# Will this change to a Trainium2 kernel pass its check?

The kernel runs 3 model parts in a row (gemma1b, dsv2, olmo1) on the 8 cores of one Trainium2 chip. It is written with Tile and Bass and kept as a source tree under src/, which a build step joins into one file. The check builds it, runs it in the instruction-level simulator with the race detector on, and compares the outputs with a reference. The source before the change passes.

## The change

~~~diff
--- a/src/common/stream.py
+++ b/src/common/stream.py
@@ -1,36 +1,35 @@
 class Stream:
-    DEPTH = 8
+    DEPTH, WINDOW, PIECE = 8, 4, 2048
     def __init__(self, tc):
-        self.tc, self.turn = tc, 0
+        self.tc, self.turn, self.flow = tc, 0, 0
         self.sems = [tc.alloc_semaphore(f"stream{i}") for i in range(self.DEPTH)]
+        self.flows = [tc.alloc_semaphore(f"flow{i}") for i in range(self.WINDOW)]
         self.left, self.ticks, self.need = tc.alloc_semaphore("left"), 0, 0
-    def sent(self, lanes, pause=()):
-        with lanes.section("sent", list(pause[:1])) as s:
+    def sent(self, lanes):
+        with lanes.section("sent", []) as s:
             s.pool.up(self.tc.nc.gpsimd.nop())
-            for t in pause:
-                self.tc.nc.gpsimd.wait_ge(s.pool.sem, s.pool.n)
-                s.pool.up(self.tc.nc.gpsimd.memset(t[:], 0.0))
             self.tc.nc.gpsimd.nop().then_inc(self.left, 1)
         self.ticks += 1
     def gate(self):
         self.need = self.ticks
-    def batch(self, *loads, queue=None):
-        queue = queue or self.tc.nc.sync
-        sem = self.sems[self.turn % self.DEPTH]
-        loads = list(loads)
+    def _issue(self, name, sem, queue, loads):
         tensors = list({id(load[0]): load[0] for load in loads}.values())
-        with self.tc.tile_critical(name=f"load{self.turn}", done={(sem, 16 * len(loads)): [t[:] for t in tensors]}):
+        with self.tc.tile_critical(name=name, done={(sem, 16 * len(loads)): [t[:] for t in tensors]}):
             if self.need:
                 queue.wait_ge(self.left, self.need)
                 self.need = 0
             for tensor, source, *dst in loads:
                 queue.dma_start(dst[0] if dst else tensor[:], source).then_inc(sem, 16)
+    def batch(self, *loads, queue=None):
+        self._issue(f"load{self.turn}", self.sems[self.turn % self.DEPTH], queue or self.tc.nc.sync, list(loads))
         self.turn += 1
     def run(self, batches):
         for loads in batches:
-            self.batch(*loads)
-def pieces(tensor, source, cuts, dst=None):
-    dst = tensor[:] if dst is None else dst
-    edges = [0, *cuts, source.shape[1]]
-    return [(tensor, source[:, a:z, :], dst[:, a:z, :]) for a, z in zip(edges, edges[1:])]
+            for tensor, source, *dst in loads:
+                dst = dst[0] if dst else tensor[:]
+                step = source.shape[1] if len(source.shape) < 3 else max(1, self.PIECE // (2 * source.shape[2]))
+                for at in range(0, source.shape[1], step):
+                    piece = slice(at, min(at + step, source.shape[1]))
+                    self._issue(f"flow{self.flow}", self.flows[self.flow % self.WINDOW], self.tc.nc.sync, [(tensor, source[:, piece], dst[:, piece])])
+                    self.flow += 1
 
--- a/src/dsv2/layer.py
+++ b/src/dsv2/layer.py
@@ -1,12 +1,9 @@
 from src.common.consts import ACT, ALU, gain
-from src.common.stream import pieces
 from src.dsv2.config import GEMMA_TILES as G, TILES
 def rows(env, name):
     return env.ins["dsv2_" + name].rearrange("(k p) n -> p k n", p=128)
 def attention_loads(env, m):
-    loads = {name: (w, rows(env, name)) for w, name in ((m.wkv, "w_kv"), (m.wq, "w_q"), (m.lift, "w_lift"))}
-    loads["w_o"] = pieces(m.wo, rows(env, "w_o"), (1,))
-    return loads
+    return {name: (w, rows(env, name)) for w, name in ((m.wkv, "w_kv"), (m.wq, "w_q"), (m.lift, "w_lift"), (m.wo, "w_o"))}
 def _fold(nc, s, m, c, w, k, freed, parts):
     g = lambda k: gain(c, "dsv2_g_a")[:, k : k + 1]
     if k + G < TILES:
--- a/src/schedule.py
+++ b/src/schedule.py
@@ -66,46 +66,36 @@
         r.gather(0, g.kvo[:])
         stream.sent(env.lanes)
         stream.gate()
-        lifts = g_layer.lift_loads(env, g)
-        stream.run(([wo], [lifts[0]], [lifts[1]]))
+        stream.run(([wo], *([load] for load in g_layer.lift_loads(env, g))))
         setup.fill_queries(nc, env.lanes, env.arena, env.c, t)
         setup.mask(nc, env.lanes, env.c, t)
         g_queries.run(env, g)
+        more, lowers = d_layer.attention_loads(env, d), g_layer.lower_loads(env, g)
+        stream.run(([more["w_kv"]], *lowers, [more["w_q"]]))
         g_entry.residual(env, g)
         g_scores.run(env, g)
         setup.load_rest(nc, env.ins, env.c, t)
         g_mix.run(env, g)
         r.scatter(1, g.yhead0[:])
         r.scatter(2, g.yhead1[:])
-        stream.sent(env.lanes)
-        stream.gate()
-        stream.batch(lifts[2])
+        d_ffn.prepare(env, d.gate0, d.gate1, d.up0, d.up1)
+        stream.run(([more["w_lift"]], [more["w_o"]], *([load] for load in d_layer.lift_loads(env, d))))
         g_attn_out.run(env, g)
         r.gather(3, g.h20[:])
         r.gather(4, g.h21[:])
-        stream.sent(env.lanes, [g.pause])
         r.gather(5, g.h2c[:])
         setup.fill_rest(nc, env.lanes, env.arena, env.c, t)
 def gemma_ffn(env, g, d):
-    stream = env.stream
-    stream.gate()
-    down0, down1 = g_layer.lower_loads(env, g)
-    more = d_layer.attention_loads(env, d)
-    stream.run(([more["w_kv"]], down0, down1, [more["w_q"]], [more["w_lift"]], more["w_o"]))
-    d_ffn.prepare(env, d.gate0, d.gate1, d.up0)
     d_keys.prepare(env, d)
     keys = d_layer.fold_kv(env, d, lambda i: range(3 * i - 12, 3 * i - 9) if i >= 4 else ())
     queries = d_layer.fold_q(env, d, lambda i: (i - 2,) if 2 <= i < 8 else range(6, 9) if i == 8 else ())
     g_ffn.first(env, g, keys, queries)
 def dsv2_attention(env, d, g, o):
     nc, tc, stream = env.nc, env.tc, env.stream
-    lifts = d_layer.lift_loads(env, d)
+    more = o_layer.loads(env, o)
     with Round(tc, [g.sumsa0[:], g.sumsa1[:], d.yall0[:], d.yall1[:], d.latall[:]]) as r:
         r.scatter(0, g.parta0[:])
         r.scatter(1, g.parta1[:])
-        stream.sent(env.lanes)
-        stream.gate()
-        stream.batch(lifts[0])
         g_ffn.lift_piece(env, g, 0, 4)
         nc.scalar.preload_act_table_set(LOG_EXP)
         g_fold.run(env, g, False, d.y0a)
@@ -113,25 +103,23 @@
         r.gather(3, d.y0a[:, FOLDED:, :])
         d_latent.run(env, d)
         r.gather(4, d.lat[:])
-        stream.sent(env.lanes, [g.pause])
-        stream.gate()
-        stream.run([load] for load in lifts[1:3])
         nc.scalar.preload_act_table_set(GELU)
         g_ffn.lift_piece(env, g, 4, 7, banks=(3, 4, 6))
-        d_ffn.prepare(env, d.up1)
         d_ffn.prepare_lower(env, d)
-        stream.batch(lifts[3])
+        stream.run(d_layer.lower_loads(env, d))
         nc.scalar.preload_act_table_set(LOG_EXP)
         d_queries.squares(env, d)
         d_queries.products(env, d, 0)
         d_queries.products(env, d, 1)
+        stream.run([load] for load in more["k"])
         d_queries.turn(env, d)
         d_keys.rotary(env, d)
         d_keys.run(env, d)
     env.nc.gpsimd.tensor_copy(env.c.y0t[:, :, :OWN], d.y0a[:])
     d_scores.run(env, d)
+    stream.run((more["qkv"][:1], more["qkv"][2:]))
 def dsv2_out(env, d, g, o):
-    stream = env.stream
+    stream, more = env.stream, o_layer.loads(env, o)
     with Round(env.tc, [d.sumsx[:], d.sums0[:], d.sums1[:], d.hall2a[:], d.hall2b0[:], d.hall2b1[:], g.sumsb[:]]) as r:
         d_mix.start(env, d)
         r.scatter(0, d.partx[:])
@@ -139,23 +127,19 @@
         r.scatter(1, d.part0[:])
         d_mix.products(env, d, 1)
         r.scatter(2, d.part1[:])
+        stream.run((more["qkv"][1:2],))
         g_ffn.lower_piece(env, g, 0, 4)
         d_attn_out.run(env, d, False)
         r.gather(3, d.h2a[:])
         g_ffn.lower_piece(env, g, 4, 9)
         r.scatter(6, g.partb[:])
+        stream.run((more["v"],))
         d_attn_out.run(env, d, True)
         r.gather(4, d.h2b0[:])
         r.gather(5, d.h2b1[:])
-        stream.sent(env.lanes, [g.pause, g.pause, g.pause])
         env.nc.scalar.preload_act_table_set(SILU)
         d_ffn.lift(env, d)
 def dsv2_ffn(env, d, g, o):
-    stream = env.stream
-    stream.gate()
-    stream.run(d_layer.lower_loads(env, d))
-    more = o_layer.loads(env, o)
-    stream.run((more["k"][:2], more["k"][2:]))
     env.nc.scalar.preload_act_table_set(LOG_EXP)
     g_fold.start(env, g, True)
     d_ffn.pack_more(env, d)
@@ -170,13 +154,10 @@
     into = [d.sumsa[:], o.hall[:], o.mixall[:], d.sumsb0[:], d.sumsb1[:], o.res[:], y0[:], y1[0][:], y1[1][:], o.rows[:]]
     with Round(tc, into) as r:
         r.scatter(0, d.parta[:])
-        env.stream.sent(env.lanes)
-        env.stream.gate()
-        more = o_layer.loads(env, o)
-        env.stream.run((more["qkv"][:1], more["qkv"][1:]))
         g_output.own(env, g, y0)
         r.to_rank0(6, g.nat[:48, :], g_output.place(y0))
         d_ffn.lift_piece(env, d, 3, 6)
+        env.stream.run((o_layer.loads(env, o)["wo"],))
         nc.scalar.preload_act_table_set(LOG_EXP)
         d_fold.first(env, d)
         o_cache.run(env, o, 0)
@@ -185,9 +166,6 @@
         o_entry.finish(env, o)
         r.gather(1, o.h[:])
         r.scatter(5, d.y1t[:, :, 0:6].rearrange("p (s n) t -> p s n t", s=8))
-        env.stream.sent(env.lanes)
-        env.stream.gate()
-        env.stream.run((more["v"], more["wo"]))
         o_scores.prepare(env, o)
         o_cache.run(env, o, 2)
         o_cache.run(env, o, 3)
~~~

## Review

The change replaces one-semaphore-per-batch loads in src/common/stream.py with piecewise loads over four "flow" semaphores, and moves many loads earlier in src/schedule.py. What does the unchanged src/schedule.py look like around the first of these moves?

~~~text
$ cat -n src/schedule.py | sed -n '1,80p'
1	import src.dsv2.attn_out as d_attn_out
2	import src.dsv2.ffn as d_ffn
3	import src.dsv2.fold as d_fold
4	import src.dsv2.keys as d_keys
5	import src.dsv2.latent as d_latent
6	import src.dsv2.layer as d_layer
7	import src.dsv2.mix as d_mix
8	import src.dsv2.output as d_output
9	import src.dsv2.plan as d_plan
10	import src.dsv2.queries as d_queries
11	import src.dsv2.scores as d_scores
12	import src.gemma1b.attn_out as g_attn_out
13	import src.gemma1b.entry as g_entry
14	import src.gemma1b.ffn as g_ffn
15	import src.gemma1b.fold as g_fold
16	import src.gemma1b.keys as g_keys
17	import src.gemma1b.layer as g_layer
18	import src.gemma1b.mix as g_mix
19	import src.gemma1b.output as g_output
20	import src.gemma1b.plan as g_plan
21	import src.gemma1b.queries as g_queries
22	import src.gemma1b.scores as g_scores
23	import src.olmo1.cache as o_cache
24	import src.olmo1.entry as o_entry
25	import src.olmo1.layer as o_layer
26	import src.olmo1.mix as o_mix
27	import src.olmo1.output as o_output
28	import src.olmo1.plan as o_plan
29	import src.olmo1.scores as o_scores
30	import src.olmo1.token as o_token
31	from src.common import setup
32	from src.common.consts import GELU, LOG_EXP, SILU
33	from src.common.env import Env
34	from src.common.exchange import Round, on_rank0
35	from src.dsv2.config import FOLDED, OWN, SPLIT
36	def run(tc, ins, outs, stack):
37	    env = Env(tc, ins, stack)
38	    nc = env.nc
39	    g = env.arena.lay("gemma", g_plan.TABLE)
40	    d = env.arena.lay("dsv2", d_plan.TABLE)
41	    o = env.arena.lay("olmo", o_plan.TABLE)
42	    t = setup.place(nc, env.arena)
43	    with tc.manual_schedule():
44	        gemma_attention(env, g, d, t)
45	        gemma_ffn(env, g, d)
46	        dsv2_attention(env, d, g, o)
47	        dsv2_out(env, d, g, o)
48	        dsv2_ffn(env, d, g, o)
49	        tail(env, g, d, o, outs)
50	def gemma_attention(env, g, d, t):
51	    nc, tc, stream = env.nc, env.tc, env.stream
52	    wk0, wk1, wq, wv, wo = g_layer.attention_loads(env, g)
53	    nc.scalar.preload_act_table_set(LOG_EXP)
54	    pid = nc.sync.partition_id()
55	    norm, *gains = setup.first_gains(env.ins, t)
56	    for loads in ([norm], [wk0], [wk1], gains):
57	        stream.batch(*loads, queue=nc.scalar)
58	    rows = g_entry.own_rows(env.ins, g, pid), g_entry.query_rows(env.ins, g, pid)
59	    stream.run(([rows[0]], setup.own_angles(env.ins, t, pid), [wv], [rows[1]], [wq], setup.query_angles(env.ins, env.c, t, pid)))
60	    setup.identity(nc, env.lanes, env.c, t)
61	    with Round(tc, [g.kvall[:], g.ysums0[:], g.ysums1[:], g.hall0[:], g.hall1[:], g.hallc[:]]) as r:
62	        g_entry.own(env, g, t)
63	        setup.fill_gains(nc, env.lanes, env.arena, env.c, t)
64	        setup.fill_own(nc, env.lanes, env.arena, env.c, t)
65	        g_keys.run(env, g, t)
66	        r.gather(0, g.kvo[:])
67	        stream.sent(env.lanes)
68	        stream.gate()
69	        lifts = g_layer.lift_loads(env, g)
70	        stream.run(([wo], [lifts[0]], [lifts[1]]))
71	        setup.fill_queries(nc, env.lanes, env.arena, env.c, t)
72	        setup.mask(nc, env.lanes, env.c, t)
73	        g_queries.run(env, g)
74	        g_entry.residual(env, g)
75	        g_scores.run(env, g)
76	        setup.load_rest(nc, env.ins, env.c, t)
77	        g_mix.run(env, g)
78	        r.scatter(1, g.yhead0[:])
79	        r.scatter(2, g.yhead1[:])
80	        stream.sent(env.lanes)
~~~

The lines showed three layouts (gemma, dsv2, olmo) placed by one arena. Where does each dsv2 tile lie, by offset?

~~~text
$ cat -n src/dsv2/plan.py | sed -n '1,80p'
1	from src.common.arena import BF16, CONST, F32, WEIGHT as W, WORK as A
2	TABLE = {
3	    "wkv": (W + 69312, [128, 16, 576], BF16),
4	    "wq": (W + 87744, [128, 16, 384], BF16),
5	    "wqr": (W + 100032, [128, 9, 128], BF16),
6	    "lift": (W + 104128, [128, 4, 512], BF16),
7	    "wo": (W + 108224, [128, 2, 2048], BF16),
8	    "gate0": (W + 116480, [128, 5568], BF16),
9	    "gate1": (W + 127616, [128, 5568], BF16),
10	    "up0": (W, [128, 5568], BF16),
11	    "up1": (W + 11136, [128, 5568], BF16),
12	    "down0": (W + 22272, [128, 6, 1024], BF16),
13	    "down1": (W + 34560, [128, 6, 1024], BF16),
14	    "wkr": (A + 25152, [128, 9, 128], BF16),
15	    "wtmp": (A + 39712, [128, 2, 576], F32),
16	    "y0a": (CONST + 5536, [128, 9, 32], BF16),
17	    "yall0": (W + 138752, [128, 8, 5, 32], BF16),
18	    "yall1": (W + 141312, [128, 8, 4, 32], BF16),
19	    "sqall": (W + 143360, [128, 9, 256], BF16),
20	    "rsq": (A + 53952, [128, 2], F32),
21	    "xga": (A + 13280, [128, 16, 6], F32),
22	    "xgb": (A + 13664, [128, 16, 26], F32),
23	    "sq": (A + 15328, [128, 9, 32], BF16),
24	    "sqa": (A + 15328, [128, 16, 6], BF16),
25	    "sqb": (A + 15520, [128, 16, 26], BF16),
26	    "lv": (A + 13280, [128, 4, 256], BF16),
27	    "rs": (A + 17376, [128, 32], F32),
28	    "lat": (A + 17504, [128, 5, 32], BF16),
29	    "latg": (A + 17824, [128, 4, 32], F32),
30	    "lsq": (A + 18336, [128, 4, 32], BF16),
31	    "lrs": (A + 18592, [128, 32], F32),
32	    "mixa": (A + 18720, [128, 2, 48], BF16),
33	    "mixb": (A + 18912, [128, 2, 208], BF16),
34	    "latall": (A + 29920, [128, 8, 5, 32], BF16),
35	    "q": (A + 32480, [128, 3, 256], BF16),
36	    "kn": (A + 34016, [128, 2, 256], BF16),
37	    "kr": (A + 16352, [128, 2, 256], BF16),
38	    "v": (A + 36064, [128, 2, 256], BF16),
39	    "t": (A + 47008, [128, 2, 256], F32),
40	    "kt": (A + 20736, [128, 2, 256], F32),
41	    "sm": (W + 146944, [128, 4, 256], F32),
42	    "st": (A + 53888, [128, 16], F32),
43	    "p": (W + 138752, [128, 4, 256], BF16),
44	    "inv": (W + 140800, [128, 2, 256], F32),
45	    "pt": (W + 144896, [128, 2, 2, 256], BF16),
46	    "partx": (A + 37088, [128, 8, 16, 6], BF16),
47	    "part0": (A + 38624, [128, 8, 8, 26], BF16),
48	    "part1": (A + 41952, [128, 8, 8, 26], BF16),
49	    "sumsx": (A + 22848, [128, 8, 16, 6], BF16),
50	    "sums0": (A + 24384, [128, 8, 8, 26], BF16),
51	    "sums1": (A + 27712, [128, 8, 8, 26], BF16),
52	    "x1": (A + 32480, [128, 16, 32], F32),
53	    "h2a": (A + 16352, [128, 16, 6], BF16),
54	    "h2b0": (A + 16544, [128, 8, 26], BF16),
55	    "h2b1": (A + 16960, [128, 8, 26], BF16),
56	    "hall2a": (A + 3328, [128, 8, 16, 6], BF16),
57	    "hall2b0": (A + 4864, [128, 8, 8, 26], BF16),
58	    "hall2b1": (A + 8192, [128, 8, 8, 26], BF16),
59	    "ha": (A + 17504, [128, 16, 48], BF16),
60	    "hb0": (A + 37088, [128, 8, 208], BF16),
61	    "hb1": (A + 40416, [128, 8, 208], BF16),
62	    "act": (A + 34560, [128, 3, 208], F32),
63	    "hida": (A + 19744, [128, 6, 48], BF16),
64	    "hidb": (A, [128, 6, 208], BF16),
65	    "parta": (A + 23232, [128, 8, 16, 6], BF16),
66	    "sumsa": (A + 24768, [128, 8, 16, 6], BF16),
67	    "partb0": (A + 37920, [128, 8, 8, 26], BF16),
68	    "partb1": (A + 41248, [128, 8, 8, 26], BF16),
69	    "sumsb0": (A + 44576, [128, 8, 8, 26], BF16),
70	    "sumsb1": (A + 47904, [128, 8, 8, 26], BF16),
71	    "y1t": (A + 51232, [128, 16, 32], BF16),
72	    "nat0": (A + 23232, [128, 1024], BF16),
73	    "nat1": (A + 20736, [128, 1024], BF16),
74	}
~~~

The printed schedule shows that gemma and dsv2 tiles come from separate tables of the same arena. Where does each gemma tile lie, by offset?

~~~text
$ cat -n src/gemma1b/plan.py | sed -n '1,80p'
1	from src.common.arena import BF16, CONST, F32, WEIGHT as W, WORK as A
2	TABLE = {
3	    "wk0": (W, [128, 4, 256], BF16),
4	    "wk1": (W + 2048, [128, 5, 256], BF16),
5	    "wv": (W + 4608, [128, 9, 256], BF16),
6	    "wq": (W + 9216, [128, 9, 256], BF16),
7	    "wo": (W + 13824, [128, 2, 1152], BF16),
8	    "gate": (W + 22080, [128, 9, 864], BF16),
9	    "up0": (W + 37632, [128, 4, 864], BF16),
10	    "up1": (W + 44544, [128, 5, 864], BF16),
11	    "down0": (W + 53184, [128, 7, 640], BF16),
12	    "down1": (W + 62144, [128, 7, 512], BF16),
13	    "xo": (A, [128, 1152], BF16),
14	    "xt": (A + 2304, [128, 9, 48], F32),
15	    "sq": (A + 4032, [128, 9, 48], BF16),
16	    "xg": (A + 4896, [128, 9, 48], F32),
17	    "rs": (A + 49600, [128, 48], F32),
18	    "kprod": (A + 6624, [128, 4, 48], F32),
19	    "ksq": (A + 7392, [128, 2, 48], BF16),
20	    "krs": (A + 7584, [128, 48], F32),
21	    "kvo": (A + 7776, [128, 4, 48], BF16),
22	    "kvall": (A + 8160, [128, 8, 4, 48], BF16),
23	    "xgo": (A + 11232, [128, 9, 48], BF16),
24	    "xq": (W + 69312, [128, 2, 1152], BF16),
25	    "sqq": (W + 73920, [128, 9, 192], BF16),
26	    "xgq": (A + 20544, [128, 9, 192], BF16),
27	    "vt": (A + 47008, [128, 2, 384], BF16),
28	    "v": (A + 43168, [128, 3, 256], BF16),
29	    "qprod": (A + 15168, [128, 4, 192], F32),
30	    "qsq": (A + 18240, [128, 2, 192], BF16),
31	    "rq": (A + 19008, [128, 2], F32),
32	    "rs2": (A + 19072, [128, 48], F32),
33	    "pause": (W + 79744, [128, 1024], BF16),
34	    "qt": (A + 19776, [128, 2, 192], BF16),
35	    "sm": (A + 20544, [128, 2, 384], F32),
36	    "p": (A + 23616, [128, 2, 384], BF16),
37	    "inv": (A + 25152, [128, 192], F32),
38	    "qraw": (A + 25920, [128, 2, 192], F32),
39	    "kraw": (A + 27456, [128, 2, 48], F32),
40	    "pt": (A + 28224, [128, 3, 192], BF16),
41	    "st": (A + 29376, [128, 16], F32),
42	    "mix": (A + 29440, [128, 2, 192], BF16),
43	    "yhead0": (A + 15168, [128, 8, 5, 24], BF16),
44	    "yhead1": (A + 17088, [128, 8, 4, 24], BF16),
45	    "ysums0": (A + 49792, [128, 8, 5, 24], BF16),
46	    "ysums1": (A + 51712, [128, 8, 4, 24], BF16),
47	    "t": (A + 30208, [128, 9, 48], F32),
48	    "h20": (A + 31936, [128, 5, 32], BF16),
49	    "h21": (A + 32256, [128, 4, 32], BF16),
50	    "h2c": (A + 32512, [128, 9, 16], BF16),
51	    "x1": (A + 45280, [128, 9, 32], F32),
52	    "x1b": (CONST + 1920, [128, 9, 16], F32),
53	    "hall0": (A + 32800, [128, 8, 5, 32], BF16),
54	    "hall1": (A + 35360, [128, 8, 4, 32], BF16),
55	    "hallc": (A + 37408, [128, 8, 9, 16], BF16),
56	    "act": (A, [128, 3, 256], F32),
57	    "hida": (A + 3072, [128, 7, 256], BF16),
58	    "hidb": (A + 52096, [128, 7, 128], BF16),
59	    "parta0": (A + 6912, [128, 8, 5, 32], BF16),
60	    "parta1": (A + 9472, [128, 8, 4, 32], BF16),
61	    "partb": (A, [128, 8, 9, 16], BF16),
62	    "sumsa0": (A + 20544, [128, 8, 5, 32], BF16),
63	    "sumsa1": (A + 23104, [128, 8, 4, 32], BF16),
64	    "sumsb": (A + 49792, [128, 8, 9, 16], BF16),
65	    "fold": (A + 11520, [128, 9, 32], F32),
66	    "fsq": (A + 12672, [128, 9, 32], BF16),
67	    "nat": (A + 20736, [128, 1152], BF16),
68	}
~~~

The two tables showed dsv2 up0, up1, down0 and down1 over gemma's weights from WEIGHT+0. How does the arena place tiles, and does it order overlapping ones?

~~~text
$ cat -n src/common/arena.py | sed -n '1,80p'
1	from types import SimpleNamespace
2	from concourse import mybir
3	BF16, F32 = mybir.dt.bfloat16, mybir.dt.float32
4	CONST, WORK, WEIGHT, END = 0, 7616, 61696, 212800
5	class Arena:
6	    def __init__(self, nc, stack):
7	        self.nc = nc
8	        self.base = -(-nc.sbuf_base // 64) * 64
9	        self.slab = stack.enter_context(nc.sbuf_tensor("arena", [128, END // 4], F32, align_bytes=64))
10	        assert nc.sbuf_base - self.base >= END, (nc.sbuf_base, self.base)
11	        self.banks = [stack.enter_context(nc.psum_tensor(f"bank{i}", [128, 512], F32)) for i in range(8)]
12	    def lay(self, prefix, table):
13	        out = {}
14	        for name, (at, shape, dtype) in table.items():
15	            size = 2 if dtype == BF16 else 4
16	            for n in shape[1:]:
17	                size *= n
18	            assert at % 32 == 0 and at + size <= END, (prefix, name, at, size)
19	            out[name] = self.nc.alloc_sbuf_tensor_at(f"{prefix}_{name}", shape, dtype, offset=self.base + at)
20	        return SimpleNamespace(**out)
21	def half(bank):
22	    return bank[:, :].bitcast(BF16)
~~~

The gemma and dsv2 tables put d.up1 at WEIGHT+11136 with 11136 bytes, to WEIGHT+22272, over g.gate, which begins at WEIGHT+22080. Which bytes does d_ffn.prepare write in the tile handed to it?

~~~text
$ grep -rnE . src/dsv2/ffn.py
1:from src.common import ffn
2:from src.common.consts import ACT, ALU
3:from src.dsv2.config import FIRST, HIDDEN_ROWS, OWN, SPLIT, TILES
4:TILES_ROWS = list(enumerate(HIDDEN_ROWS))
5:def prepare(env, *tensors):
6:    for t in tensors:
7:        env.nc.gpsimd.memset(t[:, 8 * 684 :], 0.0)
8:def prepare_lower(env, m):
9:    for t in (m.down0, m.down1):
10:        env.nc.gpsimd.memset(t[:, 5, :], 0.0)
11:def _lift(nc, s, m, banks, tiles, hid, moving, columns, split):
12:    return ffn.lift(
13:        nc, s, banks, tiles, TILES,
14:        *(lambda i, k, w=w: w[k // 8][:, 684 * (k % 8) + 128 * i : 684 * (k % 8) + 128 * i + 128] for w in ((m.gate0, m.gate1), (m.up0, m.up1))),
15:        moving,
16:        ACT.Silu, lambda i: m.act[:, i, :], lambda i: hid[: HIDDEN_ROWS[i], i, :], columns, split,
17:    )
18:def _lower(nc, s, m, banks, outs, hid, out, ready, columns, beside=None, halves=None, sent=()):
19:    ffn.lower(
20:        nc, s, banks, outs, 6,
21:        lambda n, k: (m.down0, m.down1)[n // SPLIT][:, k, 128 * (n % SPLIT) : 128 * (n % SPLIT) + 128],
22:        lambda k: hid[:, k, :], ready,
23:        out, columns, lambda bank: bank.rearrange("p (c t) -> p c t", c=8), halves, beside=beside, sent=sent,
24:    )
25:def lift(env, m):
26:    nc, b = env.nc, env.banks
27:    n, last_rows = 8 * FIRST, HIDDEN_ROWS[-1]
28:    with env.lanes.section("dsv2.lift", [m.ha, m.gate0, m.gate1, m.up0, m.up1, m.act, m.hida, *b[:7]]) as s:
29:        pe, act, dve = s.pe, s.act, s.dve
30:        clear = dve.up(nc.vector.memset(m.hida[:, 5, :], 0.0))
31:        tiles = range(len(HIDDEN_ROWS))
32:        def products(into, i, halves, w):
33:            for k in range(8 * halves.start, 8 * halves.stop):
34:                stationary = w[k // 8][:, 684 * (k % 8) + 128 * i : 684 * (k % 8) + 128 * i + 128]
35:                last = nc.tensor.matmul(into, stationary, m.ha[:, k, :], start=k == 0, stop=k == TILES - 1)
36:            return last
37:        for i in tiles:
38:            last = products(b[0][:, n * i : n * i + n], i, slice(0, 2), (m.gate0, m.gate1))
39:        gates = pe.up(last)
40:        for i in tiles:
(74 lines in all)
~~~

Lines 5 to 7 of src/dsv2/ffn.py write from element 8*684 = 5472, so byte 10944, of each tile: for d.up1 that is WEIGHT+11136+10944 = WEIGHT+22080, where g.gate begins. How does gemma's ffn read gate, and with which columns?

~~~text
$ cat -n src/gemma1b/ffn.py | sed -n '1,75p'
1	from src.common import ffn
2	from src.common.consts import ACT
3	from src.gemma1b.config import FIRST, HIDDEN_TILES, LATE, OWN, SPLIT, TILES
4	TILES_ROWS = [(i, rows) for i, (_, rows) in enumerate(HIDDEN_TILES)]
5	AT = [at for at, _ in HIDDEN_TILES]
6	ROWS = [rows for _, rows in HIDDEN_TILES]
7	def _lift(nc, s, m, banks, tiles, hid, moving, columns, split=0, between=None):
8	    return ffn.lift(
9	        nc, s, banks, tiles, TILES,
10	        lambda i, k: m.gate[:, k, AT[i] : AT[i] + ROWS[i]],
11	        lambda i, k: m.up0[:, k, AT[i] : AT[i] + ROWS[i]] if k < LATE else m.up1[:, k - LATE, AT[i] : AT[i] + ROWS[i]],
12	        moving,
13	        ACT.Gelu_apprx_tanh, lambda i: m.act[:, i, :], lambda i: hid[: ROWS[i], i, :], columns, split, between=between,
14	    )
15	def _lower(nc, s, m, banks, outs, hid, out, ready, columns, halves=None, between=None):
16	    down = lambda n, k: m.down0[: ROWS[k], k, 128 * n : 128 * n + 128] if n < SPLIT else m.down1[: ROWS[k], k, 128 * (n - SPLIT) : 128 * (n - SPLIT) + 128]
17	    ffn.lower(
18	        nc, s, banks, outs, len(ROWS), down,
19	        lambda k: hid[: ROWS[k], k, :], ready,
20	        out, columns, lambda bank: bank.rearrange("p (c t) -> p c t", c=8), halves, between,
21	    )
22	def first(env, m, early, late):
23	    nc, b = env.nc, env.banks
24	    uses = [m.hall0, m.hall1, m.gate, m.up0, m.up1, m.down0, m.down1, m.act, m.hida, m.parta0, m.parta1, *b[:7]]
25	    uses += {id(t): t for t in (*early[0], *late[0])}.values()
26	    with env.lanes.section("gemma.ffn", uses) as s:
27	        s.warm()
28	        moving = lambda k: m.hall0[:, :, k, :] if k < SPLIT else m.hall1[:, :, k - SPLIT, :]
29	        ready = _lift(nc, s, m, b[0:6], TILES_ROWS, m.hida, moving, 8 * FIRST, SPLIT, lambda i: early[1](s, i))
30	        s.release(m.hall0, m.hall1, m.gate, m.up0, m.up1, m.act, *b[:3])
31	        out = ffn.in_halves(SPLIT, m.parta0, m.parta1)
32	        _lower(nc, s, m, b[3:7], range(TILES), m.hida, out, ready, 8 * FIRST, (SPLIT, m.parta0, m.parta1), lambda i: late[1](s, i))
33	def lift_piece(env, m, first, last, banks=(0, 1, 2)):
34	    nc, lanes, b = env.nc, env.lanes, [env.banks[i] for i in banks]
35	    with lanes.section("gemma.lift", [m.hallc, m.gate, m.up0, m.up1, m.act, m.hidb, *b[: min(3, last - first)]]) as s:
36	        _lift(nc, s, m, b[0:3], TILES_ROWS[first:last], m.hidb, lambda k: m.hallc[:, :, k, :], 8 * (OWN - FIRST))
37	def lower_piece(env, m, first, last):
38	    nc, lanes, b = env.nc, env.lanes, env.banks
39	    with lanes.section("gemma.lower", [m.hidb, (m.down0, m.down1)[first // SPLIT], (m.down0, m.down1)[(last - 1) // SPLIT], m.partb, *b[3 : 3 + min(3, last - first)]]) as s:
40	        _lower(nc, s, m, b[3:6], range(first, last), m.hidb, lambda n: m.partb[:, :, n, :], (), 8 * (OWN - FIRST))
~~~

src/gemma1b/ffn.py line 10 reads g.gate. The arena places tiles at fixed offsets with alloc_sbuf_tensor_at and its own file holds no ordering. Where in lib is a bad read of overwritten memory reported?

~~~text
$ grep -rnE 'manual_schedule|another tensor|uninit|unwritten|overwritten' lib/concourse
(library or docs, not printed)
~~~

The layouts overlap by offset, so the ownership of bytes at read time matters. Where in docs is it said how Tile treats overlapping raw allocations and reads of them?

~~~text
$ grep -rnE 'overlap|alloc_sbuf_tensor_at|manual_schedule|another tensor|tile_critical' docs
(library or docs, not printed)
~~~

The docs grep pointed to docs/trainium-docs/programming-models/02-tile.md lines 140 to 184 for critical sections with done and for aliases. Are accesses through aliases ordered, and in which order?

~~~text
$ cat -n docs/trainium-docs/programming-models/02-tile.md | sed -n '118,190p'
(library or docs, not printed)
~~~

The lib grep pointed to lib/concourse/bass_interp_rust.pyi lines 453 to 465 for the check of reads. How does the simulator treat a read of bytes that another tensor has written?

~~~text
$ cat -n lib/concourse/bass_interp_rust.pyi | sed -n '445,475p'
(library or docs, not printed)
~~~

The stub of the simulator describes check_uninitialized_reads, which is on by default: with it on, a read raises if it meets bytes that nothing has written or whose latest write went through a different tensor. What are the gemma tile rows and columns in the config, so that the columns read at k = 0 are known?

~~~text
$ grep -rnE . src/gemma1b/config.py
1:TOKENS, WIDTH, TILES = 384, 1152, 9
2:HEADS, HEAD = 4, 256
3:OWN = 48
4:SPLIT = 5
5:FIRST = 32
6:EARLY = 4
7:LATE = 4
8:HIDDEN = 864
9:HIDDEN_TILES = [(m * 128, min(128, HIDDEN - m * 128)) for m in range(7)]
10:TURN = 24
11:QUERIES = 8 * TURN
12:ROWS = QUERIES // 2
~~~

The lift passes a lambda that slices g.gate from AT[i]. Does the shared lift feed that slice to a matmul for each k, and on which engine?

~~~text
$ grep -rnE . src/common/ffn.py
1:from src.common.consts import ALU
2:def lift(nc, s, banks, tiles, depth, gate, up, moving, act_fn, act, hidden, columns, split=0, between=None):
3:    pe, sc, dve = s.pe, s.act, s.dve
4:    ring, counts, fulls = 3 if split else len(banks), [], {}
5:    def products(bank, at, w, m, ks):
6:        for k in ks:
7:            last = nc.tensor.matmul(bank[: w(m, k).shape[-1], at : at + columns], w(m, k), moving(k), start=k == 0, stop=k == depth - 1)
8:        return last
9:    if split:
10:        for ks in (range(split), range(split, depth)):
11:            for i, (m, _) in enumerate(tiles[:ring]):
12:                products(banks[2 * i], 0, gate, m, ks)
13:                last = products(banks[2 * i + 1], 0, up, m, ks)
14:                if ks[-1] == depth - 1:
15:                    fulls[i] = pe.up(last)
16:    for i, (m, rows) in enumerate(tiles):
17:        wide = split and i < ring
18:        bank, second = (banks[2 * i], banks[2 * i + 1]) if wide else (banks[i % ring],) * 2
19:        at = 0 if wide else 256
20:        if not wide:
21:            if i >= ring:
22:                nc.tensor.wait_ge(dve.sem, counts[i - ring])
23:            products(bank, 0, gate, m, range(depth))
24:            fulls[i] = pe.up(products(bank, 256, up, m, range(depth)))
25:        if between:
26:            between(i)
27:        nc.scalar.wait_ge(pe.sem, fulls[i])
28:        if i >= ring:
29:            nc.scalar.wait_ge(dve.sem, counts[i - ring])
30:        lit = sc.up(nc.scalar.activation(act(i % ring)[:rows, :columns], bank[:rows, :columns], act_fn))
31:        nc.vector.wait_ge(sc.sem, lit)
32:        counts.append(dve.up(nc.vector.tensor_tensor(hidden(m), act(i % ring)[:rows, :columns], second[:rows, at : at + columns], ALU.mult)))
33:        if i + ring >= len(tiles) and (not split or len(tiles) <= ring):
34:            s.free(dve, counts[-1], bank, *[second] * bool(wide))
35:    return counts
36:def lower(nc, s, banks, outs, depth, down, hidden, ready, out, columns, view, halves=None, between=None, beside=None, sent=()):
37:    pe, sc, dve = s.pe, s.act, s.dve
38:    ring, freed, last_of = len(banks), [], {}
39:    def product(i, n, k):
40:        last = nc.tensor.matmul(banks[i % ring][:, :columns], down(n, k), hidden(k), start=k == 0, stop=k == depth - 1)
(85 lines in all)
~~~

src/common/ffn.py line 7 feeds the g.gate slice to nc.tensor.matmul for each k. HIDDEN_TILES starts at column 0 with 128 columns, so k = 0 reads the 96 columns that the moved memset covers. What does the check report for the changed kernel?

## Verdict

1. The change calls d_ffn.prepare for d.up1 in gemma_attention; before, dsv2_attention called it after both gemma.lift pieces.
2. src/dsv2/ffn.py line 7 clears each tile from element 8*684 = 5472, byte 10944. For up1 that is WEIGHT+11136+10944 = WEIGHT+22080, up to WEIGHT+11136+11136 = WEIGHT+22272. g.gate begins at WEIGHT+22080 (src/gemma1b/plan.py line 8), so g.gate[:, 0, 0:96] is lost.
3. Closed, a race on these bytes: docs/trainium-docs/programming-models/02-tile.md says that tensors which alloc_sbuf_tensor_at placed on shared bytes under different names are aliases, and that outside a critical body and at its edges Tile orders accesses to them as it does overlapping accesses to one tensor. The source order is gate load (first stream.run behind the gate), then memset, then gemma.ffn. No load of gate follows the memset. So this is likely no race.
4. gemma.ffn, tile 0, k = 0 reads g.gate[:, 0, 0:128] on nc.tensor (src/gemma1b/ffn.py line 10, src/common/ffn.py line 7). The simulator's stub says that, with check_uninitialized_reads on (the default), a read of bytes whose latest write went through another tensor raises.
5. Open: remote transfers with fewer sent calls, which weigh less. The loads on the four flow semaphores are issued in one Sync order, and each semaphore is listed in `done=`, where an increment waits until the previous section's count is complete, so likely sound. The bad read of g.gate decides.

Forecast: bad read.

## The check

~~~text
tile_stack_gemma1b_dsv2_olmo1.py: 48 modules, 1954 lines
E   concourse.bass_interp.WorkerFailure: Worker process crashed during simulation: 3 (exit code 1), 4 (exit code 1), 5 (exit code 1), 6 (exit code 1), 7 (exit code 1), 8 (exit code 1)
E   Worker 3 raised RuntimeError: Attempt to read data for sbuf tensor timed_kernel/gemma_gate_116 (id: 29) accessed memory that's potentially conflicting with
E     - timed_kernel/dsv2_up1_184 (debug: Some(OpDebugInfo(OpDebugInfoData { op_name: None, tensorizer_id: None, filename: Some("tile_stack_gemma1b_dsv2_olmo1.py"), lineno: Some(22), bass_funcname: Some("common_arena__Arena.lay"), kernel_name: Some("test_tile_stack_gemma1b_dsv2_olmo1:timed_kernel"), 
E    [len(self.mem_ids) = 208]
E   caused by RuntimeError: in instruction I-1260: OpDebugInfo(OpDebugInfoData { op_name: None, tensorizer_id: None, filename: Some("tile_stack_gemma1b_dsv2_olmo1.py"), lineno: Some(87), bass_funcname: Some("common_order__Engine.__getattr__.<locals>.call"), kernel_name: Some("test_tile_stack_gemma1b_dsv2_olmo1:timed_kernel"), 
E   (The other workers' errors are in this exception's `raised`, and on stderr.)
1 failed
~~~

## Finding the cause

The check reported the bad read that the verdict named: g.gate read while dsv2_up1 holds part of its bytes. Does clearing the tail of d.up1 behind the second gemma.lift piece, with the loads left early, let the changed kernel pass?

The message names a read of gemma_gate that meets bytes of dsv2_up1. d.up1 spans WEIGHT+11136 to WEIGHT+22272 and g.gate starts at WEIGHT+22080. The load of up1 writes 8*684 = 5472 elements, 10944 bytes, and ends at WEIGHT+22080, so it leaves g.gate whole. The memset in src/dsv2/ffn.py line 7 clears the 192 bytes behind that, which are columns 0 to 95 of g.gate at k = 0. The change moved this memset for up1 into gemma_attention of src/schedule.py, behind the gate load and ahead of gemma.ffn and the two gemma.lift pieces, whose matmuls read g.gate. Before the change it stood in dsv2_attention behind both pieces. The added argument d.up1 in the d_ffn.prepare call sets the failure off.

~~~diff
--- a/src/schedule.py
+++ b/src/schedule.py
@@ -78,7 +78,7 @@
         g_mix.run(env, g)
         r.scatter(1, g.yhead0[:])
         r.scatter(2, g.yhead1[:])
-        d_ffn.prepare(env, d.gate0, d.gate1, d.up0, d.up1)
+        d_ffn.prepare(env, d.gate0, d.gate1, d.up0)
         stream.run(([more["w_lift"]], [more["w_o"]], *([load] for load in d_layer.lift_loads(env, d))))
         g_attn_out.run(env, g)
         r.gather(3, g.h20[:])
@@ -105,6 +105,7 @@
         r.gather(4, d.lat[:])
         nc.scalar.preload_act_table_set(GELU)
         g_ffn.lift_piece(env, g, 4, 7, banks=(3, 4, 6))
+        d_ffn.prepare(env, d.up1)
         d_ffn.prepare_lower(env, d)
         stream.run(d_layer.lower_loads(env, d))
         nc.scalar.preload_act_table_set(LOG_EXP)
~~~

The kernel likely passes: g.gate keeps its first 96 columns until after the second gemma.lift piece, and the tail of d.up1 is clear well before dsv2.lift. The load of up1 stays early, as the change intended. The remaining risk is the open one, remote transfers with fewer sent calls.

~~~text
tile_stack_gemma1b_dsv2_olmo1.py: 48 modules, 1955 lines
Relative error of output 0 in the simulator: 5.159e-03
Relative error of output 1 in the simulator: 6.776e-03
Relative error of output 2 in the simulator: 7.658e-03
1 passed
~~~

The fix was run again with one part left out at a time (lines of the changed kernel):
- src/schedule.py:81: needed; without it: E   concourse.bass_interp.WorkerFailure: Worker process crashed during simulation: 1 (exit code 1), 2 (exit code 1), 3 (exit code 1), 7 (exit code 1), 8 (exit code 1)
- src/schedule.py:108: needed; without it: E   concourse.bass_interp.WorkerFailure: Worker process crashed during simulation: 1 (exit code 1), 2 (exit code 1), 3 (exit code 1), 4 (exit code 1), 5 (exit code 1), 6 (exit code 1), 7 (exit code 1)

## Why

In src/schedule.py the change moved the d_ffn.prepare call into gemma_attention and added d.up1 to it. For that tile the memset in src/dsv2/ffn.py line 7 clears WEIGHT+22080 to WEIGHT+22272, the first 192 bytes of g.gate, behind the load of g.gate and ahead of gemma.ffn, which reads it. The changed kernel failed on a read of gemma_gate that conflicted with dsv2_up1. The fix moved only this clear behind the second gemma.lift piece and left the load of d.up1 early, and the check passed; with either part of the fix left out, it failed.

The kernel failed with the tail clear of d.up1 between the load of g.gate and the gemma reads of it, and passed, before the change and after the fix, with that clear behind both gemma.lift pieces.

Read before the verdict: src/schedule.py:1-80, src/dsv2/plan.py:1-80, src/gemma1b/plan.py:1-80, src/common/arena.py:1-80, src/gemma1b/ffn.py:1-75, docs/trainium-docs/programming-models/02-tile.md:118-190, lib/concourse/bass_interp_rust.pyi:445-475.
